# Will this change to a Trainium2 kernel pass its check?

The kernel runs 4 model parts in a row (lintf, samvit, mingru, tinystar) on the 8 cores of one Trainium2 chip. It is written with Tile and Bass and kept as a source tree under src/, which a build step joins into one file. The check builds it, runs it in the instruction-level simulator with the race detector on, and compares the outputs with a reference. The source before the change passes.

## The change

~~~diff
--- a/src/lintf/second.py
+++ b/src/lintf/second.py
@@ -2,15 +2,18 @@
 from src.common.kit import OP, P
 from src.lintf import plan
 from src.lintf.config import EPS, HT, KT, N, WIDTH
-def output(k, s, half, mixed):
+def projected(k, s, half, mixed=None):
     b = plan.REST[half]
-    x, mix, x2, x2b = k.t["lin_x"], k.t["lin_mix"], k.t["lin_x2"], k.t["lin_x2b"]
+    x, mix = k.t["lin_x"], k.t["lin_mix"]
     residual = lambda m: (x[:, m * P : (m + 1) * P], k.t["ident"][:, half * N : half * N + N])
     w = mm.column_blocks([k.w["lin_wo"]], KT)
     out, m = project.project(k, s, b["out"], w, lambda kt: mix[:, kt, :], KT, KT, N, "lintf_b_o", residual, ready=lambda kt: [mixed])
     mm.idle(k, s, half, b["norm"][0])
-    xb, xf = project.split_sum(k, s, "lin", out, b["out"], [m])
-    s.holds(x, mix, x2, x2b, k.t["ident"], k.t["vec_lintf"], k.slot_of["lin_wo"])
+    s.holds(x, mix, k.t["ident"], k.t["vec_lintf"], k.slot_of["lin_wo"], k.banks[b["out"]])
+    return out, m
+def output(k, s, half, out, m):
+    xb, xf = project.split_sum(k, s, "lin", out, plan.REST[half]["out"], [m])
+    s.holds(k.t["lin_x2"], k.t["lin_x2b"])
     return xf, xb
 def normed(k, s, half, xf, xb):
     b, x2, x2b = plan.REST[half], k.t["lin_x2"], k.t["lin_x2b"]
--- a/src/mingru/plan.py
+++ b/src/mingru/plan.py
@@ -32,4 +32,5 @@
 F, U, Y = 4, 5, 6
 OUT, NORM = 7, (None, 0)
 GATE, UP, DOWN, ROWS, IDLE = 1, 2, 3, 4, 5
+TURN = (4, 5, 6, 7)
 
--- a/src/mingru/second.py
+++ b/src/mingru/second.py
@@ -3,29 +3,39 @@
 from src.common.kit import ACT, OP, P
 from src.mingru import plan
 from src.mingru.config import CT, EPS, HT, KT, N, WIDTH
-def attend(k, s):
+def attend(k, s, turner):
     z, own, x2, x2b = (k.t["min_" + n] for n in ("z", "own", "x2", "x2b"))
     residual = lambda m: (k.t["ident"][:], own[:, m, :])
     w = lambda kt, m: k.w["min_wo"][:, kt, m * P : (m + 1) * P]
     out, m = project.project(k, s, plan.OUT, w, lambda kt: z[:, kt, :], CT, KT, N, "mingru_b_o", residual, late=True)
+    turner.turn(2)
     xb, xf = project.split_sum(k, s, "min", out, plan.OUT, [m])
-    idle = (4, 5, plan.IDLE)
-    norm.feature_norm(k, s, "min", x2[:], x2b[:], k.t["min_hm"], range(KT), WIDTH, EPS, "mingru_g_m", None, plan.NORM, (xf, xb), idle)
+    marks = norm.squares(k, s, "min", x2[:], x2b[:], range(KT), WIDTH, None, plan.NORM, (xf, xb), (0, 0, 0))
+    turner.turn(1)
+    ready = norm.normalize(k, s, "min", x2[:], k.t["min_hm"], range(KT), WIDTH, EPS, "mingru_g_m", None, plan.NORM, marks)
     tables.use(k, "silu")
     s.holds(z, own, x2, x2b, *(k.t["min_" + n] for n in ("sq", "t", "rstd", "hm")), k.slot_of["min_wo"])
     s.holds(*(k.t[n] for n in ("ident", "ones", EPS, "vec_mingru", "cols_mingru")))
-def mlp(k, s):
+    return xf, ready
+def mlp(k, s, xf, ready, turner):
     h, act, hid, x2, y = (k.t["min_" + n] for n in ("hm", "act", "hid", "x2", "y"))
     outs, marks = [bank(k, b, [P, HT, N]) for b in (plan.GATE, plan.UP)], []
     for out, name in zip(outs, ("gate", "up")):
         w = mm.column_blocks([k.w[f"min_{name}{i}"] for i in range(3)], KT)
-        marks.append(mm.chain(s.pe, ((out[:, m, :], w(kt, m), h[:, kt, :]) for m in range(HT) for kt in range(KT))))
+        marks.append(mm.chain(s.pe, ((out[:, m, :], w(kt, m), h[:, kt, :]) for m in range(HT) for kt in range(KT)), after=ready[:1]))
+    turner.copy(s.dve.tensor_copy)
+    turner.copy(s.act.copy)
+    turner.copy(s.dve.tensor_copy)
+    turner.turn(3)
     m = s.act.activation(act[:], outs[0], ACT.Silu, after=[marks[0]], last=[k.banks[plan.GATE]])
     m = s.dve.tensor_tensor(hid[:], outs[1], act[:], OP.mult, after=[marks[1], m], last=[k.banks[plan.UP]])
+    turner.copy(s.act.copy)
+    turner.copy(s.act.copy)
+    turner.copy(s.dve.tensor_copy)
     out = bank(k, plan.DOWN, [P, KT, N])
     w = mm.row_blocks([k.w["min_down0"], k.w["min_down1"]], 8)
     m = mm.chain(s.pe, mm.features(lambda m: out[:, m, :], w, lambda kt: hid[:, kt, :], range(HT), range(KT)), after=[m])
-    m = s.dve.tensor_tensor(y[:], out, x2[:], OP.add, after=[m], last=[k.banks[plan.DOWN]])
+    m = s.dve.tensor_tensor(y[:], out, x2[:], OP.add, after=[xf, m], last=[k.banks[plan.DOWN]])
     s.holds(h, act, hid, x2, y, *(k.slot_of[f"min_{n}"] for n in ("gate0", "gate1", "gate2", "down0", "down1")))
     return m
 
--- a/src/mingru/stats.py
+++ b/src/mingru/stats.py
@@ -6,10 +6,11 @@
 def half_bias(k, s, cols):
     s.dve.tensor_scalar(k.t["min_halfb"][:], vectors.column(k, "mingru_b_f"), 1.5, 0.5, OP.add, OP.mult, after=[cols])
     s.holds(k.t["min_halfb"], k.t["cols_mingru"])
-def normed(k, s, m):
+def normed(k, s, m, between):
     x, sq, rs, sh, xg = k.t["sam_y"][:, 0:KT, :], k.t["min_ssq"], k.t["min_srs"], k.t["min_sh"], k.t["min_sxg"]
     g = s.dve.tensor_tensor(xg[:], x, vectors.spread(k, "mingru_g_a", 0, KT, 64), OP.mult, after=[m])
     m = s.act.activation(sq[:], x, ACT.Square, after=[m])
+    between()
     var = bank(k, plan.STATS, [P, 64])
     m = mm.chain(s.pe, ((var, k.t["ones"][:], sq[:, kt, :]) for kt in range(KT)), after=[m])
     m = norm.inverse_root(k, s, rs[:], var, 1.0 / WIDTH, EPS, [m], last=[k.banks[plan.STATS]])
--- a/src/schedule.py
+++ b/src/schedule.py
@@ -65,7 +65,7 @@
         vectors.columns(k, s, "lintf", 2)
     k.filler = sam_bias.filler(k)
     with section(k, "lin_attend1") as s:
-        x2 = lin_second.output(k, s, 1, mix.mixed(k, s, 1, mix.state(k, s)))
+        x2 = lin_second.output(k, s, 1, *lin_second.projected(k, s, 1, mix.mixed(k, s, 1, mix.state(k, s))))
         ready = lin_second.normed(k, s, 1, *x2)
         tables.use(k, "gelu")
         ring = Ring(*lin_plan.REST[1]["ring"])
@@ -77,12 +77,9 @@
 def first_half_mixed(k):
     with section(k, "lin_mixed0") as s:
         mix.mixed(k, s, 0)
-def first_half_output(k):
-    with section(k, "lin_output0") as s:
-        lin_second.output(k, s, 0, None)
-def first_half_norm(k, first):
+def first_half_norm(k):
     with section(k, "lin_norm0") as s:
-        lin_second.norm_piece(k, s, 0, first)
+        lin_second.normed(k, s, 0, None, None)
 def first_half_mlp(k):
     with section(k, "lin_mlp0") as s:
         ring = Ring(*lin_plan.REST[0]["ring"])
@@ -124,8 +121,6 @@
     take(1, "flag_sums")
     with section(k, "sam_own") as s:
         sam_second.own(k, s)
-    first_half_output(k)
-    first_half_norm(k, True)
     tables.use(k, "ln_exp")
 def mingru(k, take):
     with section(k, "sam_finish") as s:
@@ -133,19 +128,18 @@
     exchange.all_gather(k, "x", k.t["min_x"][:], k.t["sam_y"][:, 0:4, :].rearrange(FLAT), "R p c -> S p R c")
     with section(k, "min_stats") as s:
         s.raises(k.t["flag_normed"], s.dve)
-        stats.normed(k, s, None)
+        between = []
+        stats.normed(k, s, None, lambda: between.extend(lin_second.projected(k, s, 0)))
     exchange.all_gather(k, "normed", k.t["min_h"][:], k.t["min_sh"][:].rearrange(FLAT), "R p c -> S p R c")
     take(2, "flag_normed", pause=1.5)
-    first_half_norm(k, False)
+    with section(k, "lin_output0") as s:
+        lin_second.output(k, s, 0, between[0], None)
+    first_half_norm(k)
     tables.use(k, "silu")
-    with section(k, "tin_pair_keys") as s:
-        tin_keys.pair_keys(k, s)
-    with section(k, "tin_turn") as s:
-        tin_keys.turn(k, s, range(6))
     with section(k, "tin_cols") as s:
         vectors.columns(k, s, "tinystar", 4)
     with section(k, "sam_rows") as s:
-        rows.to_rows(k, s, k.t["sam_y"], k.t["sam_rows"][:], sam_plan.ROWS, copy=s.dve.tensor_copy)
+        rows.to_rows(k, s, k.t["sam_y"], k.t["sam_rows"][:], sam_plan.ROWS)
         s.holds(k.t["sam_y"], k.t["sam_rows"], k.t["ident"])
     with section(k, "min_gates") as s:
         s.raises(k.t["flag_z"], s.dve)
@@ -155,6 +149,8 @@
     take(6, "flag_z")
     with section(k, "min_own") as s:
         own.run(k, s)
+    with section(k, "tin_pair_keys") as s:
+        tin_keys.pair_keys(k, s)
     first_half_mlp(k)
     outputs.send(k, "y1")
     outputs.send(k, "y0", 0)
@@ -162,10 +158,9 @@
     take(2)
     outputs.store(k, "y1")
     outputs.store(k, "y0")
-    with section(k, "min_attend") as s:
-        min_second.attend(k, s)
-    with section(k, "min_mlp") as s:
-        min_second.mlp(k, s)
+    with section(k, "min_last") as s:
+        turner = tin_keys.Turner(k, s, min_plan.TURN)
+        min_second.mlp(k, s, *min_second.attend(k, s, turner), turner)
     tables.use(k, "ln_exp")
 def tinystar(k, take):
     with section(k, "tin_attention") as s:
--- a/src/tinystar/keys.py
+++ b/src/tinystar/keys.py
@@ -27,18 +27,22 @@
     tail = pair_up(k, s, "tin_k", k.slot_of["lin_wk"])
     for a in (0, 64):
         s.dve.tensor_copy(tail[:, :, a : a + 64], k.w["tin_k_tail"])
-def turn(k, s, pairs):
-    main, tail, kt, tt = k.w["tin_k2"], k.w["tin_k2_tail"], k.t["tin_kt"], k.t["tin_tt"]
-    ring = Ring(*plan.TURN)
-    for c in pairs:
-        b, credit = ring.take()
-        ps = bank(k, b, [P, 6, P], BF)
-        tiles = [(ps[:, j, :], main[:, c, j].rearrange("p a e -> p (a e)")) for j in range(MAIN)] + [(ps[:, MAIN, :], tail[:, c, :])]
-        m = mm.transposes(s.pe, tiles, k.t["ident"][:], after=credit)
-        copy = (s.dve.tensor_copy, s.act.copy)[c % 3 == 1]
-        copy(kt[:, c], ps[:, 0:MAIN], after=[m])
-        ring.free(b, copy(tt[:, c], ps[:, MAIN]))
-    s.holds(kt, tt, k.t["ident"], k.slot_of["lin_wk"], *(k.banks[b] for b in plan.TURN))
+class Turner:
+    def __init__(self, k, s, banks):
+        self.k, self.s, self.ring, self.next, self.turned = k, s, Ring(*banks), 0, []
+        s.holds(k.t["tin_kt"], k.t["tin_tt"], k.t["ident"], k.slot_of["lin_wk"], *(k.banks[b] for b in banks))
+    def turn(self, n):
+        k, main, tail = self.k, self.k.w["tin_k2"], self.k.w["tin_k2_tail"]
+        for c in range(self.next, self.next + n):
+            b, credit = self.ring.take()
+            ps = bank(k, b, [P, 6, P], BF)
+            tiles = [(ps[:, j, :], main[:, c, j].rearrange("p a e -> p (a e)")) for j in range(MAIN)] + [(ps[:, MAIN, :], tail[:, c, :])]
+            self.turned.append((c, b, ps, mm.transposes(self.s.pe, tiles, k.t["ident"][:], after=credit)))
+        self.next += n
+    def copy(self, copy):
+        c, b, ps, m = self.turned.pop(0)
+        copy(self.k.t["tin_kt"][:, c], ps[:, 0:MAIN], after=[m])
+        self.ring.free(b, copy(self.k.t["tin_tt"][:, c], ps[:, MAIN]))
 def pair_values(k, s):
     tail = pair_up(k, s, "tin_v", k.slot_of["tin_k"])
     m = s.dve.memset(tail, 0.0)
--- a/src/tinystar/plan.py
+++ b/src/tinystar/plan.py
@@ -35,7 +35,6 @@
     ("odd", "tin_y", [P, 6, 12], BF),
     ("recv", "tin_rows", [96, 768], BF),
 ]
-TURN = (1, 2)
 NORM_A = (0, 1)
 Q, SWAP, KN, VN = 2, 3, 4, 0
 S, MAX = (5, 6, 7), 1
~~~

## Review

The change moves the lintf half-0 output and the tinystar key turning and joins the two mingru tail sections into min_last. This look asks which files src/ holds, so that the places that set banks, slots and orders can be found.

~~~text
$ wc -l src/*
    1 src/NAME
  206 src/build.py
   58 src/common/arena.py
   27 src/common/consts.py
   18 src/common/cores.py
   38 src/common/exchange.py
   23 src/common/gelu.py
   14 src/common/kit.py
   43 src/common/mm.py
   46 src/common/norm.py
   16 src/common/project.py
   42 src/common/rank0.py
   10 src/common/ring.py
    8 src/common/rows.py
   46 src/common/section.py
    9 src/common/softmax.py
   52 src/common/stream.py
    3 src/common/tables.py
   46 src/common/vectors.py
    6 src/lintf/config.py
    8 src/lintf/loads.py
   28 src/lintf/mix.py
   25 src/lintf/norm_in.py
   36 src/lintf/plan.py
   16 src/lintf/query.py
   41 src/lintf/second.py
   34 src/lintf/state.py
    6 src/main.py
    9 src/mingru/config.py
   26 src/mingru/gates.py
    9 src/mingru/loads.py
    8 src/mingru/own.py
   34 src/mingru/plan.py
   30 src/mingru/second.py
   18 src/mingru/stats.py
   20 src/outputs.py
   40 src/samvit/attention.py
   44 src/samvit/bias.py
    7 src/samvit/config.py
    8 src/samvit/loads.py
   46 src/samvit/plan.py
   29 src/samvit/project_in.py
   40 src/samvit/second.py
  197 src/schedule.py
   30 src/setup.py
   72 src/tinystar/attention.py
   11 src/tinystar/config.py
   47 src/tinystar/keys.py
   13 src/tinystar/loads.py
   44 src/tinystar/plan.py
   35 src/tinystar/queries.py
   33 src/tinystar/second.py
 1756 total
~~~

The listing showed src/schedule.py with 197 lines, src/common/section.py, src/common/ring.py and the plan files. This look asks how src/common/section.py turns holds, banks and sections into waits.

~~~text
$ cat -n src/common/section.py | sed -n '1,46p'
1	from contextlib import contextmanager
2	NAMES = ("pe", "act", "dve", "pool")
3	class Lane:
4	    def __init__(self, name, engine, sem, done):
5	        self.engine, self.sem, self.done, self.n, self.passed = engine, sem, done, 0, {}
6	        self.serial = name == "pool"
7	    def wait(self, *marks):
8	        for lane, n in sorted(filter(None, marks), key=lambda m: m[0] is not self):
9	            if self.passed.get(id(lane), 0) < n:
10	                self.engine.wait_ge(lane.sem, n)
11	                self.passed[id(lane)] = n
12	    def count(self, inst, last=()):
13	        inst.then_inc(self.sem, 1)
14	        self.n += 1
15	        if last:
16	            self.done.setdefault((self.sem, self.n), []).extend(t[:] for t in last)
17	        return self, self.n
18	    def __getattr__(self, name):
19	        call = getattr(self.engine, name)
20	        def counted(*args, after=(), last=(), **kw):
21	            self.wait(*after, (self, self.n) if self.serial else None)
22	            return self.count(call(*args, **kw), last)
23	        return counted
24	class Section:
25	    def __init__(self, k):
26	        self.done, self.held, self.flags = {}, [], []
27	        self.lanes = [Lane(n, getattr(k, n), k.sems[n], self.done) for n in NAMES]
28	        self.pe, self.act, self.dve, self.pool = self.lanes
29	    def holds(self, *tensors):
30	        self.held += [t[:] for t in tensors]
31	    def raises(self, flag, *lanes):
32	        for lane in lanes:
33	            lane.engine.clobber_nop([lane.engine.lower_ap(flag[:])])
34	        self.flags += [(lane, flag) for lane in lanes]
35	    def close(self):
36	        for lane in self.lanes:
37	            if lane.n:
38	                self.done.setdefault((lane.sem, lane.n), []).extend(self.held)
39	        for lane, flag in self.flags:
40	            self.done.setdefault((lane.sem, lane.n), []).append(flag[:])
41	@contextmanager
42	def section(k, name):
43	    s = Section(k)
44	    with k.tc.tile_critical(name=name, done=s.done):
45	        yield s
46	        s.close()
~~~

Lines 24 to 46 of src/common/section.py show fresh lane counts for each section, and a done map handed to tile_critical which lists tiles per semaphore count. Hazards: waits lost inside min_last, and bank 7 under TURN and OUT. This look asks what squares, normalize and feature_norm in src/common/norm.py wait for, and which bank each one uses.

~~~text
$ cat -n src/common/norm.py | sed -n '1,46p'
1	from src.common import mm, vectors
2	from src.common.arena import bank
3	from src.common.kit import ACT, OP, P
4	def spread(ap, n, m):
5	    return ap.unsqueeze(1).broadcast_to([P, n, m])
6	def inverse_root(k, s, out, var, scale, eps, after, last=()):
7	    m = s.act.activation(out, var, ACT.Ln, bias=k.t[eps][:], scale=scale, after=after, last=last)
8	    return s.act.activation(out, out, ACT.Exp, scale=-0.5, after=[m])
9	def reciprocal(k, s, out, in_, eps, after, last=()):
10	    m = s.act.activation(out, in_, ACT.Ln, bias=k.t[eps][:] if eps else 0.0, after=after, last=last)
11	    return s.act.activation(out, out, ACT.Exp, scale=-1.0, after=[m])
12	def affine(s, who, out, in_, g, b, after):
13	    if who == "act":
14	        return s.act.activation(out, in_, ACT.Identity, bias=b, scale=g, after=after)
15	    return s.dve.tensor_scalar(out, in_, g, b, OP.mult, OP.add, after=after)
16	def squares(k, s, tag, x, xb, kts, width, shift, banks, after, idle=(0, 0, 0)):
17	    _, nd, n = x.shape
18	    sq, src, m = k.t[f"{tag}_sq"], x, after[0]
19	    if shift is not None:
20	        tot = bank(k, banks[0], [P, n])
21	        m = mm.chain(s.pe, ((tot, k.t["ones"][:], xb[:, kt, :]) for kt in kts), after=[after[1]])
22	        src = k.t[f"{tag}_c"][:]
23	        m = s.dve.scalar_tensor_tensor(src, spread(tot, nd, n), -1.0 / width, x, OP.mult, OP.add, after=[m, after[0]], last=[k.banks[banks[0]]])
24	    mm.idle(k, s, idle[0], banks[1])
25	    centred = m
26	    m = s.act.activation(sq[:], src, ACT.Square, after=[m])
27	    var = bank(k, banks[1], [P, n])
28	    m = mm.chain(s.pe, ((var, k.t["ones"][:], sq[:, kt, :]) for kt in kts), after=[m], last=[sq])
29	    mm.idle(k, s, idle[1], idle[2])
30	    return centred, m
31	def normalize(k, s, tag, x, h, kts, width, eps, gain, shift, banks, after=(None, None)):
32	    _, nd, n = x.shape
33	    nk = len(kts)
34	    t, rstd, src = k.t[f"{tag}_t"], k.t[f"{tag}_rstd"], x if shift is None else k.t[f"{tag}_c"][:]
35	    for lo, hi in ((0, nd), (nd, nk)):
36	        if hi > lo:
37	            g = s.dve.tensor_tensor(t[:, lo:hi, :], src[:, kts[lo] : kts[lo] + hi - lo, :], vectors.spread(k, gain, lo, hi, n), OP.mult, after=[after[0]])
38	    m = inverse_root(k, s, rstd[:], bank(k, banks[1], [P, n]), 1.0 / width, eps, [after[1]], last=[k.banks[banks[1]]])
39	    out = h if shift is None else t
40	    m = s.dve.tensor_tensor(out[:, 0:nk, :], t[:, 0:nk, :], spread(rstd[:], nk, n), OP.mult, after=[g, m])
41	    if shift is not None:
42	        m = s.dve.tensor_tensor(h[:, 0:nk, :], t[:, 0:nk, :], vectors.spread(k, shift, 0, nk, n), OP.add, after=[m])
43	    return [m] * nk
44	def feature_norm(k, s, tag, x, xb, h, kts, width, eps, gain, shift, banks, after, idle=(0, 0, 0)):
45	    marks = squares(k, s, tag, x, xb, kts, width, shift, banks, after, idle)
46	    return normalize(k, s, tag, x, h, kts, width, eps, gain, shift, banks, marks)
~~~

Both projected and attend go through project. This look asks which marks project and split_sum in src/common/project.py wait for, and on which engines the two halves of the sum run.

~~~text
$ cat -n src/common/project.py | sed -n '1,16p'
1	from src.common import mm, vectors
2	from src.common.arena import bank
3	from src.common.kit import P
4	def project(k, s, b, w, x, kts, mts, n, bias, residual=None, ready=None, late=False, idle=(0, 0)):
5	    out = bank(k, b, [P, mts, n])
6	    mms = [vectors.bias_mm(k, out[:, m, :], bias, m, n) for m in range(mts)]
7	    rest = [(out[:, m, :], *residual(m)) for m in range(mts)] if residual else []
8	    product = list(mm.features(lambda m: out[:, m, :], w, x, range(kts), range(mts), ready))
9	    if idle[0]:
10	        mm.chain(s.pe, mms + rest, ends=False)
11	        mm.idle(k, s, *idle)
12	        return out, mm.chain(s.pe, product, begins=False)
13	    return out, mm.chain(s.pe, mms + (product + rest if late else rest + product))
14	def split_sum(k, s, tag, out, b, after):
15	    m = s.act.copy(k.t[f"{tag}_x2b"][:], out, after=after)
16	    return m, s.dve.tensor_copy(k.t[f"{tag}_x2"][:], out, after=[m], last=[k.banks[b]])
~~~

Together with src/common/norm.py, those lines show that squares waits on xf, normalize waits on the marks passed to it, split_sum runs act then dve, and every read of x2 in min_last follows xf. This look asks how src/common/stream.py places weight loads and how the slots, such as lin_wk and lin_wo, get reused.

~~~text
$ cat -n src/common/stream.py | sed -n '1,52p'
1	from math import prod
2	from src.common.arena import SLOT
3	from src.common.kit import P
4	RUN = 1024
5	SEMS = 4
6	PATTERNS = {1: ("p (a) -> p a",), 2: ("p (a b) -> p a b",), 3: ("p (a b c) -> p a b c",)}
7	def whole(src, *shape):
8	    return [(lambda v: v, src)], shape
9	def strips(run, src, *shape):
10	    n = shape[-1]
11	    return [(lambda v, c=c: v[:, :, c : min(c + run, n)], src[:, :, c : min(c + run, n)]) for c in range(0, n, run)], shape
12	def cols(w, lo=0, hi=None, run=RUN):
13	    hi = w.shape[1] if hi is None else hi
14	    return strips(run, w[:, lo:hi].rearrange("(k p) n -> p k n", p=P), w.shape[0] // P, hi - lo)
15	def rows(w, lo, hi, run=RUN):
16	    return strips(run, w[lo * P : hi * P, :].rearrange("(k p) n -> p k n", p=P), hi - lo, w.shape[1])
17	def side_by_side(*ws):
18	    kk, n = ws[0].shape
19	    pieces = [(lambda v, i=i: v[:, :, i, :], w[:, :].rearrange("(k p) n -> p k n", p=P)) for i, w in enumerate(ws)]
20	    return pieces, (kk // P, len(ws), n)
21	class Stream:
22	    def __init__(self, k, groups, order):
23	        self.k, self.groups, self.order, self.next = k, list(groups), order, 0
24	        self.sems = [k.tc.alloc_semaphore(f"load{i}") for i in range(SEMS)]
25	        self.gates = k.tc.alloc_semaphore("gate")
26	    def load(self):
27	        k, i, group, sem = self.k, self.order[self.next], self.groups[self.next], self.sems[self.next % SEMS]
28	        slot, at, n, done = k.slots[i], 0, 0, {}
29	        with k.tc.tile_critical(name=f"load{self.next}", done=done):
30	            for name, (pieces, shape) in group:
31	                size = prod(shape)
32	                view = slot[:, at : at + size].rearrange(*PATTERNS[len(shape)], **dict(zip("abc", shape)))
33	                for select, src in pieces:
34	                    k.sp.dma_start(out=select(view), in_=src).then_inc(sem, 16)
35	                    n += 16
36	                k.w[name], k.slot_of[name] = view, slot
37	                at += size
38	            assert at <= SLOT, group
39	            done[(sem, n)] = [slot[:]]
40	        self.next += 1
41	    def gate(self, names, sent=False, pause=0):
42	        k, ts = self.k, [self.k.t[name][:] for name in names]
43	        with k.tc.tile_critical(name=f"gate{self.next}", done={(self.gates, 1): ts}):
44	            (k.sp.clobber_nop if sent else k.sp.keepalive_nop)([k.sp.lower_ap(t) for t in ts])
45	            if pause:
46	                k.sp.nop(cycle_cnt=int(pause * 1200))
47	            k.sp.nop().then_inc(self.gates, 1)
48	    def take(self, n, *names, sent=False, pause=0):
49	        if names:
50	            self.gate(names, sent, pause)
51	        for _ in range(n):
52	            self.load()
~~~

The stream takes its groups and order from outside src/common/stream.py, and takes are spread over the schedule. This look asks which groups and slots src/schedule.py passes to Stream at its head.

~~~text
$ cat -n src/schedule.py | sed -n '1,47p'
1	from contextlib import ExitStack
2	from src import outputs, setup
3	from src.common import arena, consts, exchange, mm, rows, tables, vectors
4	from src.common.kit import Kit
5	from src.common.ring import Ring
6	from src.common.section import section
7	from src.common.stream import Stream
8	from src.lintf import loads as lin_loads
9	from src.lintf import mix, norm_in, query, state
10	from src.lintf import plan as lin_plan
11	from src.lintf import second as lin_second
12	from src.mingru import gates, own, stats
13	from src.mingru import loads as min_loads
14	from src.mingru import plan as min_plan
15	from src.mingru import second as min_second
16	from src.samvit import attention as sam_attention
17	from src.samvit import bias as sam_bias
18	from src.samvit import loads as sam_loads
19	from src.samvit import plan as sam_plan
20	from src.samvit import project_in
21	from src.samvit import second as sam_second
22	from src.tinystar import attention as tin_attention
23	from src.tinystar import keys as tin_keys
24	from src.tinystar import loads as tin_loads
25	from src.tinystar import plan as tin_plan
26	from src.tinystar import queries
27	from src.tinystar import second as tin_second
28	SLOTS = 16
29	FLAT = "p a b -> p (a b)"
30	ORDER = [*range(16), 6, 7, 8, 9, 1, 11, 12, 13, 14, 0, 2]
31	PLANS = (consts.PLAN, vectors.PLAN, lin_plan.TENSORS, sam_plan.TENSORS, min_plan.TENSORS, tin_plan.TENSORS)
32	def run(tc, ins, outs):
33	    with ExitStack() as es:
34	        k = Kit(tc, ins, outs)
35	        es.enter_context(arena.placed(k, PLANS, SLOTS, min_plan.APART))
36	        k.gathers = outputs.gathers(k)
37	        es.enter_context(exchange.opened(k, k.gathers))
38	        es.enter_context(tc.manual_schedule())
39	        groups = [*lin_loads.loads(ins), *sam_loads.loads(ins), *min_loads.loads(ins), *tin_loads.loads(ins)]
40	        groups[15:15] = [tin_loads.past(ins, "k")]
41	        groups[24:24] = [tin_loads.past(ins, "v")]
42	        take = Stream(k, groups, ORDER).take
43	        setup.first(k, take)
44	        lintf(k, take)
45	        samvit(k, take)
46	        mingru(k, take)
47	        tinystar(k, take)
~~~

ORDER at line 30 gives loads 16 to 26 the slots 6, 7, 8, 9, 1, 11, 12, 13, 14, 0, 2. This look asks which weights each group in src/lintf/loads.py holds.

~~~text
$ grep -rnE '\(\"|def |return|side_by_side|whole|cols\(|rows\(|^ +\[|\+' src/lintf/loads.py
2:def loads(ins):
3:    yield [("lin_wk", cols(ins["lintf_w_k"])), ("lin_wv", cols(ins["lintf_w_v"]))]
4:    yield [("lin_wq", cols(ins["lintf_w_q"])), ("lin_wo", cols(ins["lintf_w_o"]))]
6:        yield [(f"lin_up{i}", cols(ins["lintf_w_mup"], i * 1024, i * 1024 + 1024))]
8:        yield [(f"lin_down{i}", rows(ins["lintf_w_mdown"], i * 8, i * 8 + 8))]
~~~

The change leaves open how pair_up shapes its views. This look asks, in src/tinystar/keys.py, which bytes of the lin_wk slot pair_keys writes, which engines write them, and which marks stand before the transposes of turn.

~~~text
$ cat -n src/tinystar/keys.py | sed -n '1,47p'
1	from src.common import mm
2	from src.common.arena import bank
3	from src.common.kit import BF, OP, P
4	from src.common.ring import Ring
5	from src.tinystar import plan
6	from src.tinystar.config import FAR, MAIN, PAIRS
7	def masks(k, s):
8	    m = k.t["tin_masks"]
9	    view = m[:].rearrange("p i (c a h) -> p i c a h", c=PAIRS, a=2)
10	    z = s.pool.memset(m[:], 0.0)
11	    s.pool.memset(view[0:64, 0, :, 1, :], FAR, after=[z])
12	    s.pool.memset(view[64:128, 0, :, 0, :], FAR)
13	    by_seq = m[:, 1].rearrange("p (b h) -> p b h", h=12)
14	    s.pool.affine_select(by_seq, by_seq, [[-1, 12], [0, 12]], OP.is_equal, FAR, base=0, channel_multiplier=1)
15	    for name in ("q", "kn", "vn"):
16	        s.pool.memset(k.t["tin_" + name][:], 0.0)
17	    s.holds(m, *(k.t["tin_" + n] for n in ("q", "kn", "vn")))
18	def pair_up(k, s, name, slot):
19	    main = k.w[name].rearrange("p (c a) (j e) -> p c a j e", a=2, e=64)
20	    dst = slot[:, 0:3840].rearrange("p (c j a e) -> p c j a e", c=PAIRS, j=MAIN, a=2)
21	    for a in range(2):
22	        s.dve.tensor_copy(dst[:, :, :, a, :], main[:, :, a])
23	    k.w[name + "2"], k.w[name + "2_tail"] = dst, slot[:, 3840:4608].rearrange("p (c e) -> p c e", c=PAIRS)
24	    s.holds(slot, k.slot_of[name])
25	    return k.w[name + "2_tail"]
26	def pair_keys(k, s):
27	    tail = pair_up(k, s, "tin_k", k.slot_of["lin_wk"])
28	    for a in (0, 64):
29	        s.dve.tensor_copy(tail[:, :, a : a + 64], k.w["tin_k_tail"])
30	def turn(k, s, pairs):
31	    main, tail, kt, tt = k.w["tin_k2"], k.w["tin_k2_tail"], k.t["tin_kt"], k.t["tin_tt"]
32	    ring = Ring(*plan.TURN)
33	    for c in pairs:
34	        b, credit = ring.take()
35	        ps = bank(k, b, [P, 6, P], BF)
36	        tiles = [(ps[:, j, :], main[:, c, j].rearrange("p a e -> p (a e)")) for j in range(MAIN)] + [(ps[:, MAIN, :], tail[:, c, :])]
37	        m = mm.transposes(s.pe, tiles, k.t["ident"][:], after=credit)
38	        copy = (s.dve.tensor_copy, s.act.copy)[c % 3 == 1]
39	        copy(kt[:, c], ps[:, 0:MAIN], after=[m])
40	        ring.free(b, copy(tt[:, c], ps[:, MAIN]))
41	    s.holds(kt, tt, k.t["ident"], k.slot_of["lin_wk"], *(k.banks[b] for b in plan.TURN))
42	def pair_values(k, s):
43	    tail = pair_up(k, s, "tin_v", k.slot_of["tin_k"])
44	    m = s.dve.memset(tail, 0.0)
45	    for a in (0, 64):
46	        last = s.dve.tensor_copy(tail[a : a + 64, :, a : a + 64], k.w["tin_v_tail"][a : a + 64], after=[m])
47	    return last
~~~

Slot 0 takes lin_wk, since load 0 goes to ORDER entry 0, and pair_keys writes tin_k2 there; load 25 also goes to slot 0. This look asks whether any take of the stream exists besides those in setup and schedule.

~~~text
$ grep -rnE 'take\(|\.load\(|\.take\b' src
src/tinystar/keys.py:34:        b, credit = ring.take()
src/schedule.py:42:        take = Stream(k, groups, ORDER).take
src/schedule.py:56:    take(7, "flag_state", pause=1.5)
src/schedule.py:61:    vectors.load(k, "samvit", k.pool)
src/schedule.py:62:    vectors.load(k, "mingru", k.pool)
src/schedule.py:101:    take(7, "flag_k")
src/schedule.py:110:    vectors.load(k, "tinystar", k.pool)
src/schedule.py:124:    take(1, "flag_sums")
src/schedule.py:138:    take(2, "flag_normed", pause=1.5)
src/schedule.py:155:    take(6, "flag_z")
src/schedule.py:162:    take(2)
src/common/stream.py:48:    def take(self, n, *names, sent=False, pause=0):
src/common/stream.py:52:            self.load()
src/common/gelu.py:7:        ms, (b, credit) = range(lo, min(lo + per, hts)), ring.take()
src/common/gelu.py:18:        ms, (b, credit) = range(lo, lo + per), ring.take()
src/common/ring.py:4:    def take(self):
src/setup.py:9:    vectors.load(k, "first", k.act)
src/setup.py:14:    take(1)
src/setup.py:15:    vectors.load(k, "lintf", k.sp)
src/setup.py:16:    take(1)
src/setup.py:18:    sam_bias.load(k, k.sp)
~~~

The takes fix the load numbers, and the groups of the last two loads are not yet read. This look asks which tinystar weights follow the past keys and values in src/tinystar/loads.py.

~~~text
$ cat -n src/tinystar/loads.py | sed -n '1,13p'
1	from src.common.stream import cols, rows, side_by_side, whole
2	def cache(past):
3	    main = whole(past[:, 0, 0:640, :].rearrange("b (p j) e -> p b (j e)", j=5), 12, 320)
4	    tail = past[:, 0, 640:704, :].rearrange("(c a) p e -> a p c e", a=2)
5	    return main, ([(lambda v, a=a: v[a * 64 : a * 64 + 64], tail[a]) for a in range(2)], (6, 64))
6	def past(ins, c):
7	    main, tail = cache(ins[f"tinystar_{c}_past"])
8	    return [(f"tin_{c}", main), (f"tin_{c}_tail", tail)]
9	def loads(ins):
10	    yield [("tin_wq", cols(ins["tinystar_w_q"]))]
11	    yield [("tin_wkk", side_by_side(ins["tinystar_w_k"], ins["tinystar_w_k"])), ("tin_wv", cols(ins["tinystar_w_v"]))]
12	    yield [("tin_wo", cols(ins["tinystar_w_o"]))]
13	    yield [("tin_up0", cols(ins["tinystar_w_up"])), ("tin_down0", rows(ins["tinystar_w_down"], 0, 3))]
~~~

Groups 22 to 26 read tin_wq, tin_wkk, past values, tin_wo, tin_up0. The bank hazard in min_last still depends on the ring. This look asks in what order src/common/ring.py hands out banks 4, 5, 6 and 7 and which credit it gives with bank 7.

~~~text
$ cat -n src/common/ring.py | sed -n '1,10p'
1	class Ring:
2	    def __init__(self, *banks):
3	        self.banks, self.at, self.credit = banks, 0, {}
4	    def take(self):
5	        b = self.banks[self.at % len(self.banks)]
6	        self.at += 1
7	        return b, self.credit.get(b, ())
8	    def free(self, b, mark):
9	        self.credit[b] = [mark]
10	        return mark
~~~

The ring hands out 4, 5, 6, then 7, with empty credit for 7; in trace order the gate chain waits for ready, later on dve than the OUT read. This look asks how src/tinystar/attention.py uses tin_kt and tin_tt, so that the effect of changed keys shows.

~~~text
$ cat -n src/tinystar/attention.py | sed -n '1,50p'
1	from src.common import mm, softmax
2	from src.common.arena import bank
3	from src.common.kit import ACT, BF, OP, P, X
4	from src.tinystar import plan
5	from src.tinystar.config import KT, MAIN, PAIRS
6	TILES = (3, 3, 1)
7	def scores(k, s, g, after, less=None):
8	    kt, tt, q, kn, mask = (k.t["tin_" + n] for n in ("kt", "tt", "q", "kn", "masks"))
9	    out = bank(k, plan.S[g], [P, TILES[g], 144])
10	    qc = lambda c: q[:, c].rearrange("p a h -> p (a h)")
11	    mms = []
12	    if less is not None:
13	        for i in range(2):
14	            row = less[:, i, :].unsqueeze(1).broadcast_to([72, TILES[g], 72])
15	            mms.append((out[:, :, i * 72 : i * 72 + 72], k.t["ones"][0:72, :], row))
16	    for j in range(3 * g, min(3 * g + 3, MAIN)):
17	        mms += [(out[:, j % 3, c * 24 : c * 24 + 24], kt[:, c, j, :], qc(c)) for c in range(PAIRS)]
18	    if g == 1:
19	        mms += [(out[:, 2, c * 24 : c * 24 + 24], tt[:, c, :], qc(c)) for c in range(PAIRS)] + [(out[:, 2, :], k.t["ident"][:], mask[:, 0, :])]
20	    if g == 2:
21	        mms += [(out[:, 0, :], kn[:], q[:].rearrange("p c a h -> p (c a h)")), (out[:, 0, :], k.t["ident"][:], mask[:, 1, :])]
22	    return out, mm.chain(s.pe, mms, after=after)
23	def maxima(k, s, queries, new_key):
24	    m1, m2, m3, mx, d = (k.t["tin_" + n] for n in ("m1", "m2", "m3", "m", "d"))
25	    out, m = scores(k, s, 0, queries)
26	    a = s.dve.tensor_reduce(m1[:], out.rearrange("p j c -> p c j"), X, OP.max, after=[m])
27	    out, m = scores(k, s, 1, ())
28	    b = s.dve.tensor_reduce(m2[:], out.rearrange("p j c -> p c j"), X, OP.max, after=[m])
29	    out, m = scores(k, s, 2, [new_key])
30	    mm.idle(k, s, 7, plan.OUT)
31	    m = s.dve.tensor_tensor(m1[:], m1[:], m2[:], OP.max, after=[a, b, m])
32	    m = s.dve.tensor_tensor(m3[:], m1[:], out[:, 0, :], OP.max, after=[m])
33	    tp = bank(k, plan.MAX, [72, 2, P], BF)
34	    m = mm.transposes(s.pe, ((tp[:, i, :], m3[:, i * 72 : i * 72 + 72]) for i in range(2)), k.t["ident"][:], after=[m])
35	    mm.idle(k, s, 3, plan.OUT)
36	    m = s.dve.tensor_reduce(mx[:], tp, X, OP.max, negate=True, after=[m])
37	    diagonal = k.t["ident"][0:72, 0:72].unsqueeze(1).broadcast_to([72, 2, 72])
38	    m = s.dve.tensor_tensor(d[:], diagonal, mx[:].unsqueeze(2).broadcast_to([72, 2, 72]), OP.mult, after=[m])
39	    s.holds(m1, m2, m3, mx, d, k.banks[plan.MAX])
40	    return m
41	def probabilities(k, s, less):
42	    p, marks = k.t["tin_p"], []
43	    for g, n in enumerate(TILES):
44	        out, m = scores(k, s, g, [less], k.t["tin_d"])
45	        m = s.act.activation(p[:, 3 * g : 3 * g + n, :], out, ACT.Exp, after=[m])
46	        marks += [m] * n
47	    s.holds(p, *(k.t["tin_" + n] for n in ("kt", "tt", "q", "kn", "masks")), *(k.banks[b] for b in plan.S))
48	    return marks
49	def values(k, s, ready, new_value, paired):
50	    p, vn, rinv, mix, tmp = (k.t["tin_" + n] for n in ("p", "vn", "rinv", "mix", "tmp"))
~~~

In src/tinystar/attention.py, scores multiplies kt and tt with the queries, so changed keys reach the outputs. The question now is whether the check reports wrong values from slot 0.

## Verdict

1. The change moves the half-0 output projection into min_stats, pair_keys behind min_own, and the turns into min_last, behind take(2) at schedule.py:162.
2. Old order: pair_keys wrote tin_k2 into the lin_wk slot and turn read it before take(2).
3. Groups: lin_wk first, then at the end tin_wq 22, tin_wkk 23, past v 24, tin_wo 25. Takes 1+1+7+7+1+2+6 come to 25, so take(2) starts with load 25. ORDER[0] = ORDER[25] = 0: lin_wk and tin_wo share slot 0.
4. The load waits for pair_keys through done, and the turns wait for the load, so this is no race or cycle. Slot 0 is one tensor and fully written, so likely no bad read. tin_wo then lies over tin_k2. The turned keys are then output weights, and scores (attention.py:17-19) multiplies them with the queries. This weighs most and fires.
5. Bank 7 (OUT, then TURN) has empty credit, but the gate chain on pe waits for ready, which follows the dve read of split_sum. Banks 4 and 5 return through credits.

Forecast: wrong values.

## The check

~~~text
tile_stack_lintf_samvit_mingru_tinystar.py: 50 modules, 1614 lines
Relative error of output 0 in the simulator: 2.576e-03
Relative error of output 1 in the simulator: 3.557e-03
Relative error of output 2 in the simulator: 4.569e-03
Relative error of output 3 in the simulator: 1.054e-01
E   AssertionError: relative error 1.054240e-01 > 2e-2 in output 3
E   assert 0.10542404013702268 < 0.02
1 failed
~~~

## Finding the cause

The check gave the answer: wrong values, output 3 at 1.054e-01 against 2e-2, with outputs 0 to 2 below it. By ORDER, slot 10 holds load 10, sam_up0, and no later load names it. This look asks which functions read sam_up and which sections call them.

~~~text
$ grep -rnE 'sam_up|sam_second\.|def up|def sums|def finish|slots\[|k\.slots' src
src/outputs.py:19:def finish(k):
src/tinystar/second.py:26:def finish(k, s):
src/samvit/loads.py:6:        yield [(f"sam_up{i}", cols(ins["samvit_w_up"], i * 768, i * 768 + 768, run=384))]
src/samvit/second.py:16:def up(k, s, who):
src/samvit/second.py:18:    w = mm.column_blocks([k.w["sam_up0"], k.w["sam_up1"]], 6)
src/samvit/second.py:20:    s.holds(h, hid, k.t["ident"], k.t["vec_samvit"], k.slot_of["sam_up0"], k.slot_of["sam_up1"])
src/samvit/second.py:28:def sums(k, s):
src/samvit/second.py:36:def finish(k, s, first):
src/schedule.py:110:        sam_second.attend(k, s, sam_attention.run(k, s))
src/schedule.py:113:    with section(k, "sam_up_own") as s:
src/schedule.py:114:        sam_second.up(k, s, "o")
src/schedule.py:119:        sam_second.sums(k, s)
src/schedule.py:123:        sam_second.own(k, s)
src/schedule.py:127:        sam_second.finish(k, s, 4)
src/common/arena.py:45:        k.slots = [nc.alloc_sbuf_tensor_at(f"slot{i}", [P, SLOT], BF, offset=base + i * SLOT * 2) for i in range(slots)]
src/common/stream.py:28:        slot, at, n, done = k.slots[i], 0, 0, {}
src/common/gelu.py:4:def up(k, s, ring, h, ready, w, kts, hts, n, bias, hid, per=None):
src/lintf/second.py:32:def up(k, s, ring, ready=(None,) * KT):
~~~

The bodies of the readers of sam_up decide whether the slot is finished before the mingru part. This look asks in src/samvit/second.py whether finish or sums read sam_up after the sam_sums section, and what up holds.

~~~text
$ cat -n src/samvit/second.py | sed -n '1,40p'
1	from src.common import gelu, mm, norm, project
2	from src.common.kit import OP
3	from src.common.ring import Ring
4	from src.samvit import plan
5	from src.samvit.config import EPS, FOLD, HT, KT, N, WIDTH
6	def attend(k, s, mixed):
7	    y, mix, x2, x2b, h = (k.t[n] for n in ("lin_y1", "sam_mix", "sam_x2", "sam_x2b", "sam_ho"))
8	    residual = lambda m: (k.t["ident"][:], y[:, FOLD[m], :])
9	    w = mm.column_blocks([k.w["sam_wo"]], KT)
10	    out, m = project.project(k, s, plan.OUT, w, lambda kt: mix[:, kt, :], KT, KT, N, "samvit_b_o", residual, ready=lambda kt: [mixed], idle=(2, plan.IDLE))
11	    xb, xf = project.split_sum(k, s, "sam", out, plan.OUT, [m])
12	    idle = (3, 4, plan.MLP[0])
13	    norm.feature_norm(k, s, "sam", x2[:], x2b[:], h, range(KT), WIDTH, EPS, "samvit_g_m", "samvit_b_m", plan.NORM_M, (xf, xb), idle)
14	    s.holds(y, mix, x2, x2b, h, *(k.t["sam_" + n] for n in ("sq", "c", "t", "rstd")), k.slot_of["sam_wo"])
15	    s.holds(*(k.t[n] for n in ("ident", "ones", EPS, "vec_samvit", "cols_samvit")))
16	def up(k, s, who):
17	    h, hid = k.t["sam_h" + who], k.t["sam_hid" + who]
18	    w = mm.column_blocks([k.w["sam_up0"], k.w["sam_up1"]], 6)
19	    ring = Ring(*plan.UP[who])
20	    s.holds(h, hid, k.t["ident"], k.t["vec_samvit"], k.slot_of["sam_up0"], k.slot_of["sam_up1"])
21	    marks = gelu.up(k, s, ring, lambda kt: h[:, kt, :], [None] * KT, w, KT, HT, N, "samvit_b_up", hid, per=4)
22	    mm.idle(k, s, 2 if who == "o" else 0, plan.IDLE)
23	    return marks
24	def down(k, s, who, ready, bias=None):
25	    s.holds(k.t["sam_hid" + who], k.slot_of["sam_down0"], k.slot_of["sam_down1"])
26	    w = mm.row_blocks([k.w["sam_down0"], k.w["sam_down1"]], 6)
27	    return gelu.down(k, s, Ring(*plan.DOWN[who]), k.t["sam_hid" + who], ready, w, HT, KT, N, bias, parts=2)
28	def sums(k, s):
29	    for lo, b, out, m in down(k, s, "p", up(k, s, "p")):
30	        s.act.copy(k.t["sam_send"][:, lo : lo + KT // 2, :], out, after=[m], last=[k.t["sam_send"], k.banks[b]])
31	def own(k, s):
32	    for lo, b, out, m in down(k, s, "o", [None] * HT, "samvit_b_down"):
33	        at = slice(lo, lo + KT // 2)
34	        s.dve.tensor_tensor(k.t["sam_own"][:, at, :], out, k.t["sam_x2"][:, at, :], OP.add, after=[m], last=[k.banks[b]])
35	    s.holds(k.t["sam_own"], k.t["sam_x2"], k.t["ident"], k.t["vec_samvit"])
36	def finish(k, s, first):
37	    y, own, recv = k.t["sam_y"], k.t["sam_own"], k.t["sam_recv"]
38	    marks = [s.dve.tensor_tensor(y[:, at, :], own[:, at, :], recv[:, at, :], OP.add) for at in (slice(0, first), slice(first, KT))]
39	    s.holds(y, own, recv)
40	    return marks[0]
~~~

The result showed that up, called by sam_up_own and sam_sums, reads sam_up0, both before min_stats; finish and own do not. Slot 10 then stays unused by later loads in ORDER. The question for this run is whether sending tin_wo to slot 10 brings output 3 under 2e-2.

The message names output 3, with relative error 1.054e-01 against 2e-2. pair_keys (keys.py) builds tin_k2 and its tail in the lin_wk slot, slot 0, since lin_wk is in load 0. The 26th load, number 25, holds tin_wo, and ORDER in schedule.py sends it to slot 0 as well; it is the first load of take(2) behind lin_mlp0. Before the change, tin_turn had read tin_k2 before that take. The change put the six turns into min_last, behind take(2), so the load overwrites tin_k2 first and Turner transposes the weights of tin_wo into tin_kt and tin_tt. The scores of tinystar then use these bytes as past keys. The Turner call in min_last set it off; ORDER was left as it was.

~~~diff
--- a/src/schedule.py
+++ b/src/schedule.py
@@ -27,7 +27,7 @@
 from src.tinystar import second as tin_second
 SLOTS = 16
 FLAT = "p a b -> p (a b)"
-ORDER = [*range(16), 6, 7, 8, 9, 1, 11, 12, 13, 14, 0, 2]
+ORDER = [*range(16), 6, 7, 8, 9, 1, 11, 12, 13, 14, 10, 2]
 PLANS = (consts.PLAN, vectors.PLAN, lin_plan.TENSORS, sam_plan.TENSORS, min_plan.TENSORS, tin_plan.TENSORS)
 def run(tc, ins, outs):
     with ExitStack() as es:
~~~

The check likely passes: slot 10 held sam_up0, whose last reader is sam_sums, well before take(2), and no other load in ORDER after 15 goes there. Slot 0 then keeps the paired keys until the turns, and output 3 likely falls near the other errors.

~~~text
tile_stack_lintf_samvit_mingru_tinystar.py: 50 modules, 1614 lines
Relative error of output 0 in the simulator: 2.576e-03
Relative error of output 1 in the simulator: 3.557e-03
Relative error of output 2 in the simulator: 4.569e-03
Relative error of output 3 in the simulator: 5.099e-03
1 passed
~~~

## Why

In the changed kernel, pair_keys in src/tinystar/keys.py writes tin_k2 and its tail into slot 0, the slot of lin_wk. ORDER in src/schedule.py also sends load 25, tin_wo, to slot 0. That load is the first of the take(2) after first_half_mlp, and the change moved the turns behind it into min_last. Turner thus transposes bytes of tin_wo into tin_kt and tin_tt, which scores in src/tinystar/attention.py multiplies with the queries. The check reported output 3 at 1.054e-01; with only the ORDER entry of load 25 changed from 0 to 10, it passed at 5.099e-03.

In these runs, output 3 failed where tin_wo was loaded into slot 0 between pair_keys and the turns, and passed where the turns preceded that load or tin_wo went to slot 10.

Read before the verdict: src/common/section.py:1-46, src/common/norm.py:1-46, src/common/project.py:1-16, src/common/stream.py:1-52, src/schedule.py:1-47, src/tinystar/keys.py:1-47, src/tinystar/loads.py:1-13, src/common/ring.py:1-10, src/tinystar/attention.py:1-50.
